# Will this change to a Trainium2 kernel pass its check?

The kernel runs 3 model parts in a row (aimv2, helium, llama1b) on the 8 cores of one Trainium2 chip. It is written with Tile and Bass and kept as a source tree under src/, which a build step joins into one file. The check builds it, runs it in the instruction-level simulator with the race detector on, and compares the outputs with a reference. The source before the change passes.

## The change

~~~diff
--- a/src/aimv2/front.py
+++ b/src/aimv2/front.py
@@ -1,13 +1,13 @@
 from src.aimv2 import attend, norm, qkv
 from src.common import pe
 def run(nc, A, L, W, R):
-    norm.gains(nc, A, L, W)
-    pe.warm(nc, A, L, 9)
+    pe.warm(nc, A, L, 13)
     factors = [norm.factor(nc, A, L, W, i) for i in range(4)]
     turned, hT = {}, {}
     def turn(i):
         turned[i] = norm.turn(nc, A, L, W, R, i, norm.rows(nc, A, L, i, factors[i]))
     turn(0)
+    norm.gains(nc, A, L, W)
     pe.warm(nc, A, L, 2)
     turn(1)
     hT[0] = norm.gain(nc, A, L, R, 0, turned[0])
--- a/src/aimv2/loads.py
+++ b/src/aimv2/loads.py
@@ -7,7 +7,7 @@
     x, ident = ins["aimv2_x"], slice(0, 128)
     W.load("consts", table[:, ident], part=A["consts"][:, ident], key="ident", queue=nc.scalar)
     for i in range(4):
-        W.load("a_x", x[config.rows_of(i):config.rows_of(i) + 128, :], part=A["a_x"][:, i, :], key=("a_x", i))
+        W.load("a_x", x[config.rows_of(i):config.rows_of(i) + 128, :], part=A["a_x"][:, i, :], key=("a_x", i), queue=nc.scalar if i % 2 else None)
     for c, g in enumerate(("aimv2_g_a", "aimv2_g_m")):
         W.load("a_g2", ins[g][:].rearrange("(p k) -> p k", k=8), part=A["a_g2"][:, c, :], key=("a_g2", c), queue=nc.scalar)
     for name in ("k", "q", "v"):
--- a/src/aimv2/mlp.py
+++ b/src/aimv2/mlp.py
@@ -22,11 +22,11 @@
         L.dve.last(A[f"a_hid{c}"], A[f"a_sil{c}"])
         L.act.last(A[f"a_sil{c}"])
         L.pe.last(A[f"a_hmT{c}"])
-def down(nc, A, L, R, name):
+def down(nc, A, L, R, name, banks):
     c, first, count = config.PARTS[name]
     w = config.PIECES[c][1]
     n = 64 // w
-    for j in range(count // n):
+    for j in banks:
         bank = R.take(nc.tensor)
         for i in range(n):
             last = pe.group(nc, A.f32(bank)[:, i * 8 * w:(i + 1) * 8 * w],
@@ -34,5 +34,5 @@
         at = L.pe.up(last)
         out = A[f"a_yp{name}"][:, :, j * n:(j + 1) * n, :].rearrange("p s c t -> p c s t")
         evac.leave(nc, A, L, R, "dve" if j % 2 else "act", bank, at, out, A.f32(bank).rearrange("p (c s t) -> p c s t", c=n, s=8))
-    L.ends(A, act=f"a_yp{name}", dve=f"a_yp{name}")
+        L.ends(A, **{"dve" if j % 2 else "act": f"a_yp{name}"})
 
--- a/src/aimv2/norm.py
+++ b/src/aimv2/norm.py
@@ -4,7 +4,7 @@
 ALU = mybir.AluOpType
 def gains(nc, A, L, W):
     W.hold(nc.vector, ("a_g2", 0), ("a_g2", 1))
-    L.dve.up(nc.vector.tensor_copy(out=A["a_g"][:, :, :], in_=A["a_g2"][:, :, :]))
+    L.dve.hold(nc.vector, L.dve.up(nc.vector.tensor_copy(out=A["a_g"][:, :, :], in_=A["a_g2"][:, :, :])))
     L.dve.last(A["a_g2"])
 def factor(nc, A, L, W, i):
     ss = A["a_ss"][:, i:i + 1]
--- a/src/aimv2/stages.py
+++ b/src/aimv2/stages.py
@@ -41,14 +41,13 @@
         L.ends(A, pe="a_wo a_mixS a_sq ones consts", act="a_xrT a_x1 a_sq a_rs eps", dve="a_xrT a_x1 a_xg a_g a_rs")
     for c in range(3):
         K.X.move(K.A[f"a_hmT{c}"][:, :, :, :], K.A[f"a_hm{c}"][:, :, :], repeat="R p k t -> S p R k t")
-    K.resume("last", h_loads.raw("v"), h_loads.output(0, 1, 2))
     with K.section("helium_fold_q") as (nc, A, L, W, R):
         fold.gains(nc, A, L, W)
         fold.chunks(nc, A, L, W, "q", range(6))
         L.ends(A, dve="h_g2 h_g")
         angles.turn(nc, A, L, R)
         pe.warm(nc, A, L, 20)
-def up(K, c, folds):
+def up(K, c, folds, *more):
     with K.section(f"aimv2_up{c}") as (nc, A, L, W, R):
         if c == 2:
             nc.scalar.preload_act_table_set("silu_and_others")
@@ -56,18 +55,23 @@
             hidden.up(nc, A, L, R, c, m)
             for name, ks in folds[m]:
                 fold.chunks(nc, A, L, W, name, ks)
+            if m == 0 and more:
+                L.pe.hold(nc.sync, 1)
+                for load in more:
+                    load(nc, A, W, K.ins)
         if c:
             nc.scalar.preload_act_table_set(norms.TABLES)
         L.ends(A, pe="a_wg a_wu")
-def down(K, name, folds=()):
+def down(K, name, banks=(0, 1), folds=()):
     c, _, count = config.PARTS[name]
     with K.section(f"aimv2_down{name}") as (nc, A, L, W, R):
-        hidden.down(nc, A, L, R, name)
+        hidden.down(nc, A, L, R, name, banks)
         for what, ks in folds:
             fold.chunks(nc, A, L, W, what, ks)
         L.ends(A, pe=f"a_wd a_hid{c}")
-    K.X.move(K.A[f"a_rp{name}"][:, :, :, :], K.A[f"a_yp{name}"][:, :, :, :].rearrange("p s k t -> p (s k t)"), "parts",
-             rearrange="R p (S k t) -> S p R k t", sizes=dict(R=8, S=8, k=count, t=config.PIECES[c][1]))
+    if banks[-1] == 1:
+        K.X.move(K.A[f"a_rp{name}"][:, :, :, :], K.A[f"a_yp{name}"][:, :, :, :].rearrange("p s k t -> p (s k t)"), "parts",
+                 rearrange="R p (S k t) -> S p R k t", sizes=dict(R=8, S=8, k=count, t=config.PIECES[c][1]))
 def close(K, c):
     names = [name for name, (piece, _, _) in config.PARTS.items() if piece == c]
     with K.section(f"aimv2_close{c}") as (nc, A, L, W, R):
--- a/src/common/norms.py
+++ b/src/common/norms.py
@@ -4,14 +4,14 @@
 TABLES = "natural_log_exp_and_others"
 EPS = {1e-5: 0, 1e-6: 1}
 def constants(nc, A, L):
+    L.dve.hold(nc.tensor, L.dve.up(nc.vector.memset(A["zeros"][:, :], 0.0)))
+    L.dve.last(A["zeros"])
     for value, c in EPS.items():
         L.pool.up(nc.gpsimd.memset(A["eps"][:, c:c + 1], value))
     L.pool.up(nc.gpsimd.memset(A["ones"][:, :], 1.0))
-    L.pool.up(nc.gpsimd.memset(A["zeros"][:, :], 0.0))
     L.pool.up(nc.gpsimd.memset(A["row1"][:, :], 1.0))
-    L.pool.last(A["eps"], A["ones"], A["zeros"], A["row1"])
+    L.pool.last(A["eps"], A["ones"], A["row1"])
     L.pool.hold(nc.scalar, L.pool.n)
-    L.pool.hold(nc.tensor, L.pool.n)
 def root(nc, A, L, sums, out, n, eps):
     rows = sums.shape[0]
     a = L.act.up(nc.scalar.activation(out=out, in_=sums, func=ACT.Ln, scale=1.0 / n, bias=A["eps"][0:rows, EPS[eps]:EPS[eps] + 1]))
--- a/src/helium/qkv.py
+++ b/src/helium/qkv.py
@@ -10,27 +10,26 @@
         out = A.f32(bank)[:, c * w:(c + 1) * w].rearrange("p (i r t) -> p r i t", r=8, t=16)
         last = pe.group(nc, out, ((A[name][:, k, at:at + 128], y[:, :, k, :].rearrange("p r (i t) -> p r i t", t=16)) for k in range(8)))
     return bank, L.pe.up(last)
-def first(nc, A, L, R, part):
-    cs = rope.tables(nc, A, L, R, part, rope.factors(nc, A, L, R, part))
+def factors(nc, A, L, R, part):
+    rope.tables(nc, A, L, R, part, rope.factors(nc, A, L, R, part))
+    L.ends(A, dve=f"h_csT h_csr{part} h_rs{part}")
+def keys(nc, A, L, R, part):
     bank, n = product(nc, A, L, R, part, 0)
-    L.dve.hold(nc.vector, cs)
-    d = rope.products(nc, A, L, part, bank, n, 0, 2)
+    rope.products(nc, A, L, part, bank, n, 0, 2)
     R.free(bank, L.dve)
-    L.ends(A, pe="h_fq h_fk", dve=f"h_csT h_csr{part}")
-    return d
-def second(nc, A, L, R, part, d=0):
+    L.ends(A, pe=f"a_yT{part} h_fq h_fk", dve=f"h_csr{part} h_qc{part}")
+def values(nc, A, L, R, part):
     w = 128 * (1 + part)
     bank, n = product(nc, A, L, R, part, 2)
-    rope.sums(nc, A, L, R, part, 0, 2, d)
-    L.dve.hold(nc.vector, d)
-    d = rope.products(nc, A, L, part, bank, n, 2, 3)
-    v = A[f"h_vb{part}"][:, :]
-    n = L.dve.up(nc.vector.tensor_tensor(out=v, in0=A.f32(bank)[:, w:2 * w], in1=A[f"h_rs{part}"][:, :], op=ALU.mult))
+    rope.products(nc, A, L, part, bank, n, 2, 3)
+    L.dve.up(nc.vector.tensor_tensor(out=A[f"h_vb{part}"][:, :], in0=A.f32(bank)[:, w:2 * w], in1=A[f"h_rs{part}"][:, :], op=ALU.mult))
     R.free(bank, L.dve)
-    rope.sums(nc, A, L, R, part, 2, 3, d)
-    L.dve.hold(nc.tensor, n)
+    L.ends(A, pe=f"a_yT{part} h_fq h_fv", dve=f"h_rs{part} h_csr{part} h_qc{part} h_vb{part}")
+def sums(nc, A, L, R, part):
+    v = A[f"h_vb{part}"]
+    for a, b in ((0, 2), (2, 3)):
+        rope.sums(nc, A, L, R, part, a, b, 0)
     evac.turned(nc, A, L, R, "act", [v[:, i * 128:(i + 1) * 128] for i in range(1 + part)], consts.get(A, "ident"),
                 128, 128, A["h_v"][:, part:2 * part + 1, :], "p (i e) -> p i e", e=128)
-    L.ends(A, pe=f"a_yT{part} h_fq h_fv h_qc{part} h_vb{part} consts", act="h_qr h_v",
-           dve=f"h_rs{part} h_csr{part} h_qc{part} h_vb{part}")
+    L.ends(A, pe=f"h_qc{part} h_vb{part} consts", act="h_qr h_v")
 
--- a/src/helium/stages.py
+++ b/src/helium/stages.py
@@ -6,16 +6,18 @@
     with K.section("helium_scout") as (nc, A, L, W, R):
         scouting.run(nc, A, L, R)
     K.X.move(K.A["h_scoutA"][:, :, :, :], K.A["h_scout"][:, :, :], repeat="R p h t -> S p R h t")
-def project(K, p):
-    with K.section(f"helium_qkv{p}") as (nc, A, L, W, R):
-        qkv.second(nc, A, L, R, p, qkv.first(nc, A, L, R, p))
-def project_first(K):
-    with K.section("helium_kq1") as (nc, A, L, W, R):
-        qkv.first(nc, A, L, R, 1)
-        L.ends(A, pe="a_yT1", dve="h_rs1 h_qc1")
-def project_second(K):
-    with K.section("helium_qv1") as (nc, A, L, W, R):
-        qkv.second(nc, A, L, R, 1)
+def factors(K, p):
+    with K.section(f"helium_factors{p}") as (nc, A, L, W, R):
+        qkv.factors(nc, A, L, R, p)
+def keys(K, p):
+    with K.section(f"helium_keys{p}") as (nc, A, L, W, R):
+        qkv.keys(nc, A, L, R, p)
+def values(K, p):
+    with K.section(f"helium_values{p}") as (nc, A, L, W, R):
+        qkv.values(nc, A, L, R, p)
+def sums(K, p):
+    with K.section(f"helium_sums{p}") as (nc, A, L, W, R):
+        qkv.sums(nc, A, L, R, p)
 def touch(K):
     with K.section("helium_touch") as (nc, A, L, W, R):
         scouting.touch(nc, A, L)
--- a/src/llama1b/project.py
+++ b/src/llama1b/project.py
@@ -13,16 +13,18 @@
     L.dve.up(nc.vector.tensor_reduce(out=A["l_s16"][:, :], in_=A["l_sq"][:, :, :].rearrange("p j b -> p b j"), axis=X, op=ALU.add))
     L.ends(A, act="h_x3A l_sq", dve="h_x3A l_h l_g l_sq l_s16")
 def run(nc, A, L, R):
-    other = R.take(nc.tensor)
+    bank, other = R.keep(R.take(nc.tensor)), R.take(nc.tensor)
+    def product(name, first, width):
+        return pe.group(nc, A.f32(bank)[0:16, first:first + width], ((A["l_h"][:, j, :], A[name][:, j, :]) for j in range(16)))
+    product("l_wk", 256, 64)
+    product("l_wv", 320, 64)
     ss = A.f32(other)[0:16, 0:1]
     n = L.pe.up(nc.tensor.matmul(ss, A["l_s16"][:, :], A["l_ones"][:, :], start=True, stop=True))
+    L.pe.up(product("l_wq", 0, 256))
     L.pe.hold(nc.scalar, n)
-    n = norms.root(nc, A, L, ss, A["l_rs"][:, :], 2048, config.EPS)
+    norms.root(nc, A, L, ss, A["l_rs"][:, :], 2048, config.EPS)
     R.free(other, L.act)
-    bank = R.take(nc.tensor)
-    for name, cols in (("l_wk", slice(256, 320)), ("l_wv", slice(320, 384)), ("l_wq", slice(0, 256))):
-        last = pe.group(nc, A.f32(bank)[0:16, cols], ((A["l_h"][:, j, :], A[name][:, j, :]) for j in range(16)))
-    q = L.pe.up(last)
+    L.pe.last(A.banks[bank])
     L.ends(A, pe="l_h l_wq l_wk l_wv l_s16 l_ones", act="l_rs eps")
-    return bank, q, n
+    return bank
 
--- a/src/llama1b/rope.py
+++ b/src/llama1b/rope.py
@@ -2,9 +2,7 @@
 from src.common import consts, evac
 from src.llama1b import config
 ALU = mybir.AluOpType
-def turn(nc, A, L, R, bank, q, rs):
-    L.pe.hold(nc.vector, q)
-    L.act.hold(nc.vector, rs)
+def turn(nc, A, L, R, bank):
     psum, a, b = A.f32(bank)[0:16, :], A["l_a"], A["l_b"]
     x = psum[:, 0:320].rearrange("p (h c e) -> p h c e", h=5, c=2)
     def table(name, c):
--- a/src/llama1b/stages.py
+++ b/src/llama1b/stages.py
@@ -22,7 +22,10 @@
         L.dve.hold(nc.gpsimd, 1)
 def project(K):
     with K.section("llama1b_project") as (nc, A, L, W, R):
-        rope.turn(nc, A, L, R, *projections.run(nc, A, L, R))
+        K.held = projections.run(nc, A, L, R)
+def turn(K):
+    with K.section("llama1b_rope") as (nc, A, L, W, R):
+        rope.turn(nc, A, L, R, K.held)
 def place(K):
     with K.section("llama1b_place") as (nc, A, L, W, R):
         rope.place(nc, A, L, R)
--- a/src/schedule.py
+++ b/src/schedule.py
@@ -13,66 +13,76 @@
     with K.exchanges():
         aimv2.attention(K)
         aimv2.output(K)
-        aimv2.up(K, 0, ((("q", (6,)),), (("q", (7,)),), (("k", (0, 1)),)))
-        aimv2.down(K, "0", (("k", (2, 3)),))
+        aimv2.up(K, 0, ((("q", (6,)),), (("q", (7,)),), (("k", (0, 1)),)), h_loads.raw("v"), h_loads.output(0, 1, 2))
+        aimv2.down(K, "0", folds=(("k", (2, 3)),))
         K.resume("parts", h_loads.output(3), l_loads.weights("k", "v"))
         aimv2.up(K, 1, ((("k", (4, 5, 6)),), (("k", (7,)), ("v", (0, 1))), (("v", (2, 3, 4)),)))
         aimv2.close(K, 0)
-        aimv2.down(K, "10")
+        aimv2.down(K, "10", (0,))
         aimv2.factor(K, 0)
-        aimv2.down(K, "11", (("v", (5, 6, 7)),))
+        aimv2.down(K, "10", (1,))
+        aimv2.down(K, "11", folds=(("v", (5, 6, 7)),))
         helium.touch(K)
         K.resume("parts", l_loads.weights("q"))
         aimv2.up(K, 2, ((), (), ()))
         helium.scout(K)
         aimv2.close(K, 1)
-        aimv2.down(K, "2")
+        aimv2.down(K, "2", (0,))
         aimv2.factor(K, 1)
+        aimv2.down(K, "2", (1,))
         llama.tables(K)
         helium.residual(K, (0,))
         helium.answer(K)
         K.resume("last", l_loads.cache("K"), l_loads.cache("V"), l_loads.output)
-        helium.project(K, 0)
+        helium.factors(K, 0)
+        helium.keys(K, 0)
+        helium.values(K, 0)
+        helium.factors(K, 1)
+        helium.sums(K, 0)
+        helium.keys(K, 1)
         helium.scores(K, 0)
+        helium.values(K, 1)
+        llama.gain(K)
+        llama.project(K)
         helium.divide(K, 0)
         helium.turn_weights(K, 0)
         helium.mix(K, 0)
-        helium.project_first(K)
-        llama.gain(K)
+        llama.turn(K)
+        llama.pairs(K, "K", (0,))
+        llama.keys(K, range(0, 4))
+        helium.sums(K, 1)
+        llama.place(K)
+        llama.pairs(K, "K", (1,))
+        llama.keys(K, range(4, 8))
+        llama.scores(K)
+        helium.scores(K, 1)
         helium.send(K, 0)
-        llama.project(K)
-        helium.project_second(K)
-        llama.pairs(K, "K")
-        llama.keys(K, range(0, 8))
-        llama.place(K)
-        llama.scores(K)
-        for i in (1, 2):
-            helium.scores(K, i)
+        llama.exponents(K)
         helium.divide(K, 1)
+        helium.scores(K, 2)
+        llama.divide(K)
         helium.turn_weights(K, 1)
-        llama.exponents(K)
-        helium.divide(K, 2)
-        llama.pairs(K, "V", (0,))
-        llama.divide(K)
+        llama.turn_weights(K)
         helium.mix(K, 1)
         helium.send(K, 1)
+        for c in (0, 1):
+            llama.pairs(K, "V", (c,))
+        helium.divide(K, 2)
+        llama.mix(K)
         helium.turn_weights(K, 2)
-        llama.turn_weights(K)
-        llama.pairs(K, "V", (1,))
         helium.mix(K, 2)
         helium.send(K, 2)
-        llama.mix(K)
+        llama.output(K)
+        helium.residual(K, (1, 2))
+        helium.output(K, 0)
+        store_block(K, outs, 0, 2)
         aimv2.close(K, 2)
-        helium.residual(K, (1, 2))
-        llama.output(K)
-        helium.output(K, 0)
         aimv2.rows(K)
         for c in range(3):
             aimv2.result(K, c)
         for i in range(4):
             rows = slice(i * 128, (i + 1) * 128)
             store(K, outs[0][rows, :], K.A["a_y0A"][:, i, :])
-        store_block(K, outs, 0, 2)
         helium.output(K, 1)
         helium.output(K, 2)
         store_block(K, outs, 1)
~~~

## Review

The diff makes llama1b/project.py keep a PSUM bank through R.keep and A.banks, hands it over as K.held, and removes waits in llama1b/rope.py. Where are the keep, take, free, last, ends, hold and resume functions defined?

~~~text
$ grep -rnE 'def (keep|take|free|last|ends|hold|up|section|resume|exchanges|move|load|raw|leave|warm)\b|banks|^class ' src
src/aimv2/stages.py:51:def up(K, c, folds):
src/aimv2/norm.py:20:    banks = []
src/aimv2/norm.py:25:        banks.append((bank, L.pe.up(last)))
src/aimv2/norm.py:26:    return banks
src/aimv2/norm.py:27:def gain(nc, A, L, R, i, banks):
src/aimv2/norm.py:28:    for g, (bank, at) in enumerate(banks):
src/aimv2/mlp.py:6:def up(nc, A, L, R, c, m):
src/aimv2/mlp.py:8:    banks = []
src/aimv2/mlp.py:12:        banks.append((bank, L.pe.up(pe.group(nc, out, ((A[name][:, k, at:at + w], hT[:, :, k, :]) for k in range(8))))))
src/aimv2/mlp.py:14:    L.pe.hold(nc.scalar, banks[0][1])
src/aimv2/mlp.py:15:    s = L.act.up(nc.scalar.activation(out=sil, in_=A.f32(banks[0][0])[0:w, 0:n], func=ACT.Silu))
src/aimv2/mlp.py:16:    R.free(banks[0][0], L.act)
src/aimv2/mlp.py:17:    L.pe.hold(nc.vector, banks[1][1])
src/aimv2/mlp.py:19:    L.dve.up(nc.vector.tensor_tensor(out=A[f"a_hid{c}"][0:w, m, :], in0=sil, in1=A.f32(banks[1][0])[0:w, 0:n], op=ALU.mult))
src/aimv2/mlp.py:20:    R.free(banks[1][0], L.dve)
src/aimv2/front.py:14:    first = qkv.banks(nc, R)
src/aimv2/front.py:23:    second = qkv.banks(nc, R)
src/aimv2/attend.py:12:    L.dve.last(A.banks[bank])
src/aimv2/qkv.py:4:def banks(nc, R):
src/aimv2/qkv.py:16:def leave(nc, A, L, R, held, h, name, on, at):
src/common/kit.py:4:class Kit:
src/common/kit.py:14:    def exchanges(self):
src/common/kit.py:18:    def warm(self, count):
src/common/kit.py:21:    def resume(self, group, *loads):
src/common/kit.py:29:    def section(self, name):
src/common/arena.py:9:class Arena:
src/common/arena.py:12:        self.banks = [nc.alloc_psum_tensor(f"bank{i}", (128, 512), F32) for i in range(8)]
src/common/arena.py:33:        return self.banks[b][:, :]
src/common/arena.py:35:        return self.banks[b][:, :].bitcast(BF)
src/common/stream.py:1:class Stream:
src/common/stream.py:8:    def load(self, name, src, part=None, key=None, queue=None):
src/common/stream.py:22:    def hold(self, engine, *keys):
src/common/lanes.py:2:class Lane:
src/common/lanes.py:5:    def up(self, ins, by=1):
src/common/lanes.py:9:    def hold(self, engine, n):
src/common/lanes.py:13:    def last(self, *tensors):
src/common/lanes.py:15:class Lanes:
src/common/lanes.py:22:    def ends(self, A, **names):
src/common/lanes.py:27:    def section(self, name):
src/common/evac.py:9:def leave(nc, A, L, R, on, bank, at, out, in_, scale=1.0):
(79 lines in all)
~~~

The grep placed the bank memory in src/common/arena.py, where eight PSUM banks are allocated, the lanes in src/common/lanes.py, and sections and resume in src/common/kit.py; it did not show the definition of keep or take. How does arena.py place SBUF tiles and how does it let tiles share bytes?

~~~text
$ cat -n src/common/arena.py | sed -n '1,60p'
1	from src.common import layout
2	from src.common.dtypes import BF, F32
3	BASE = 16512
4	def width(shape, dtype):
5	    n = 2 if dtype == BF else 4
6	    for s in shape[1:]:
7	        n *= s
8	    return (n + 31) // 32 * 32
9	class Arena:
10	    def __init__(self, nc):
11	        self.nc, self.end, self.t, self.ready = nc, BASE, {}, {}
12	        self.banks = [nc.alloc_psum_tensor(f"bank{i}", (128, 512), F32) for i in range(8)]
13	    def place(self, name, shape, dtype=BF):
14	        t = self.nc.alloc_sbuf_tensor_at(name, tuple(shape), dtype, offset=self.end)
15	        self.end += width(shape, dtype)
16	        self.t[name] = t
17	        return t
18	    def plan(self, *tables):
19	        todo = {name: (shape, dtype) for table in tables for name, shape, dtype in table}
20	        for generations in layout.REGIONS:
21	            start = top = self.end
22	            for names in generations:
23	                self.end = start
24	                for name in names:
25	                    self.place(name, *todo.pop(name))
26	                top = max(top, self.end)
27	            self.end = top
28	        for name, (shape, dtype) in todo.items():
29	            self.place(name, shape, dtype)
30	    def __getitem__(self, name):
31	        return self.t[name]
32	    def f32(self, b):
33	        return self.banks[b][:, :]
34	    def bf16(self, b):
35	        return self.banks[b][:, :].bitcast(BF)
~~~

Arena.plan takes layout.REGIONS: the generations of a region start at one offset, so tiles of different generations can share bytes. The diff spreads the uses of h_qc0, h_vb0, h_rs0 and a_yp2 over more sections. Which generations do the regions in src/common/layout.py list?

~~~text
$ grep -rnE . src/common/layout.py
1:REGIONS = (
2:    (("a_x", "a_hs", "a_hT", "a_wq", "a_wk", "a_wv", "a_qT", "a_kT", "a_v", "a_mixT"),
3:     ("a_sil0", "a_sil1", "a_sil2", "a_hid0", "a_hid1", "a_hid2", "l_K2", "l_V", "l_wq", "l_wk", "l_wv")),
4:    (("a_p",), ("a_yp0", "a_yp2"), ("a_rows0", "a_rows2")),
5:    (("a_pT",), ("a_yp10", "a_yp11"), ("a_rows1",)),
6:    (("a_wo",), ("l_KT", "l_wo")),
7:    (("h_wq", "h_wk", "h_wv"),
8:     ("h_qc0", "h_vb0", "h_qc1", "h_vb1", "h_qr", "h_p0", "h_p1", "h_p2", "l_pT", "l_dg", "l_vx", "l_M", "l_kn", "l_a", "l_b")),
9:    (("l_K",), ("h_pT1", "h_pT2", "l_p")),
10:    (("a_wg", "a_wu", "a_wd"), ("l_V20", "l_V21", "l_qk", "l_v", "h_rs1", "h_csr1"), ("l_y2",)),
11:    (("a_x1", "a_xg"), ("l_yp",)),
12:    (("h_cs", "h_cs2"), ("h_rs0", "h_csr0", "s_qc", "s_qr", "s_vb", "s_v", "s_p", "s_pT", "s_stat")),
13:)
~~~

In layout.py line 11 a_x1 and a_xg share bytes with l_yp; line 10 puts l_y2 in a later generation of the region of h_rs1, h_csr1 and l_qk, and line 9 puts h_pT1 over l_K. The diff moves llama.output before aimv2.close(K, 2). Where are a_x1, a_xg, l_yp and l_y2 read, written and ended?

~~~text
$ grep -rnE 'a_x1|a_xg|l_yp|l_y2|a_yp|a_rows|a_rp' src
src/aimv2/stages.py:41:        L.ends(A, pe="a_wo a_mixS a_sq ones consts", act="a_xrT a_x1 a_sq a_rs eps", dve="a_xrT a_x1 a_xg a_g a_rs")
src/aimv2/stages.py:69:    K.X.move(K.A[f"a_rp{name}"][:, :, :, :], K.A[f"a_yp{name}"][:, :, :, :].rearrange("p s k t -> p (s k t)"), "parts",
src/aimv2/stages.py:91:    y0, rows, (first, w) = K.A["a_y0A"], K.A[f"a_rows{c}"], config.PIECES[c]
src/aimv2/output.py:20:    x1 = A["a_x1"][:, ks, :]
src/aimv2/output.py:26:    L.dve.up(nc.vector.tensor_tensor(out=A["a_xg"][:, ks, :], in0=x1, in1=A["a_g"][:, 1, ks].unsqueeze(2).to_broadcast((128, 4, 64)),
src/aimv2/output.py:43:    n = L.dve.up(nc.vector.tensor_tensor(out=A[f"a_hm{c}"][:, :, :], in0=A["a_xg"][:, :, first:first + w],
src/aimv2/mlp.py:35:        out = A[f"a_yp{name}"][:, :, j * n:(j + 1) * n, :].rearrange("p s c t -> p c s t")
src/aimv2/mlp.py:37:    L.ends(A, act=f"a_yp{name}", dve=f"a_yp{name}")
src/aimv2/close.py:12:    n = L.pe.up(pe.group(nc, out, ((consts.get(A, "ident"), A[f"a_rp{name}"][:, r, :, :]) for r in range(8))))
src/aimv2/close.py:13:    L.pe.last(A[f"a_rp{name}"])
src/aimv2/close.py:15:    n = L.dve.up(nc.vector.tensor_tensor(out=A[f"a_y{c}"][:, ks, :], in0=out, in1=A["a_x1"][:, ks, at:at + w], op=ALU.add))
src/aimv2/close.py:17:    L.dve.last(A[f"a_y{c}"], A["a_x1"])
src/aimv2/close.py:41:        evac.leave(nc, A, L, R, "dve" if h else "act", bank, at, A[f"a_rows{c}"][:, h * 512:(h + 1) * 512], A.f32(bank)[0:w, :])
src/aimv2/close.py:42:    L.ends(A, pe=f"a_y{c} consts", act=f"a_rows{c}", dve=f"a_rows{c}")
src/aimv2/plan.py:11:    ("a_xrT", (128, 8, 64), BF), ("a_x1", (128, 8, 64), F32), ("a_sq", (128, 8, 64), BF), ("a_xg", (128, 8, 64), F32),
src/aimv2/plan.py:18:        (f"a_y{_c}", (128, 8, _w), BF), (f"a_rows{_c}", (_w, 1024), BF),
src/aimv2/plan.py:24:    TENSORS += [(f"a_yp{_n}", (128, 8, _k, config.PIECES[_c][1]), BF), (f"a_rp{_n}", (128, 8, _k, config.PIECES[_c][1]), BF)]
src/aimv2/plan.py:26:RECEIVED = ("a_mixS", "a_hmT0", "a_hmT1", "a_hmT2", "a_rp0", "a_rp10", "a_rp11", "a_rp2", "a_yT0", "a_yT1", "a_yrsA0", "a_yrsA1", "a_y0A")
src/schedule.py:81:        store(K, outs[2][:, :], K.A["l_y2"][:, :])
src/common/layout.py:4:    (("a_p",), ("a_yp0", "a_yp2"), ("a_rows0", "a_rows2")),
src/common/layout.py:5:    (("a_pT",), ("a_yp10", "a_yp11"), ("a_rows1",)),
src/common/layout.py:10:    (("a_wg", "a_wu", "a_wd"), ("l_V20", "l_V21", "l_qk", "l_v", "h_rs1", "h_csr1"), ("l_y2",)),
src/common/layout.py:11:    (("a_x1", "a_xg"), ("l_yp",)),
src/llama1b/stages.py:47:    K.X.to_first(K.A["l_rp"][:, :], lambda r: [(K.A["l_rp"][16 * r:16 * r + 16, :], K.A["l_yp"][:, :])])
src/llama1b/output.py:6:                     16, 512, A["l_yp"][:, cols])
src/llama1b/output.py:7:    L.ends(A, pe="l_M l_wo", act="l_yp", dve="l_yp")
src/llama1b/output.py:25:        evac.leave(nc, A, L, R, "dve" if n % 2 else "act", bank, at, A["l_y2"][:, cols], out)
src/llama1b/output.py:26:    L.ends(A, pe="l_rp consts", act="l_y2", dve="l_y2")
src/llama1b/plan.py:12:    ("l_dg", (64, 64), BF), ("l_M", (128, 2, 16), BF), ("l_yp", (16, 2048), BF), ("l_rp", (128, 2048), BF), ("l_y2", (16, 2048), BF),
~~~

src/aimv2/output.py line 26 reads a_x1 through x1, close.py line 15 reads a_x1 and llama1b/output.py writes l_yp, whose 4096 bytes per partition cover the 2048 of a_x1 on 16 partitions by plan.py. Hazard one: l_yp written over a_x1 before close 2 reads a_x1. Which columns of a_x1 does close.py read, and what waits does it have?

~~~text
$ cat -n src/aimv2/close.py | sed -n '1,44p'
1	from concourse import mybir
2	from src.aimv2 import config
3	from src.common import consts, evac, norms, pe
4	from src.helium import config as helium
5	ALU = mybir.AluOpType
6	ACT = mybir.ActivationFunctionType
7	def reduce(nc, A, L, R, name):
8	    c, first, count = config.PARTS[name]
9	    at, w = config.PIECES[c]
10	    bank, ks = R.take(nc.tensor), slice(first, first + count)
11	    out = A.f32(bank)[:, 0:128].rearrange("p (k t) -> p k t", k=count)
12	    n = L.pe.up(pe.group(nc, out, ((consts.get(A, "ident"), A[f"a_rp{name}"][:, r, :, :]) for r in range(8))))
13	    L.pe.last(A[f"a_rp{name}"])
14	    L.pe.hold(nc.vector, n)
15	    n = L.dve.up(nc.vector.tensor_tensor(out=A[f"a_y{c}"][:, ks, :], in0=out, in1=A["a_x1"][:, ks, at:at + w], op=ALU.add))
16	    R.free(bank, L.dve)
17	    L.dve.last(A[f"a_y{c}"], A["a_x1"])
18	    return n
19	def squares(nc, A, L, name, at):
20	    c, first, count = config.PARTS[name]
21	    ks = slice(first, first + count)
22	    L.dve.hold(nc.scalar, at)
23	    return L.act.up(nc.scalar.activation(out=A[f"a_ysq{c}"][:, ks, :], in_=A[f"a_y{c}"][:, ks, :], func=ACT.Square))
24	def factor(nc, A, L, R, c, at):
25	    L.act.hold(nc.tensor, at)
26	    bank, sq = R.take(nc.tensor), A[f"a_ysq{c}"]
27	    s = A.f32(bank)[0:1, 0:config.PIECES[c][1]]
28	    L.pe.hold(nc.scalar, L.pe.up(pe.group(nc, s, ((A["ones"][:, 0:1], sq[:, k, :]) for k in range(8)))))
29	    norms.root(nc, A, L, s, A[f"a_yrs{c}"][:, :], 1024, helium.EPS)
30	    R.free(bank, L.act)
31	    L.ends(A, pe=f"a_ysq{c} ones", act=f"a_ysq{c} a_yrs{c} eps")
32	def rows(nc, A, L, R, c):
33	    w, n = config.PIECES[c][1], {}
34	    for h in range(2):
35	        bank = R.take(nc.tensor)
36	        for k in range(8):
37	            last = nc.tensor.matmul(A.f32(bank)[0:w, k::8], A[f"a_y{c}"][:, k, :], consts.get(A, "ident")[:, h * 64:(h + 1) * 64],
38	                                    start=True, stop=True)
39	        n[h] = bank, L.pe.up(last)
40	    for h, (bank, at) in n.items():
41	        evac.leave(nc, A, L, R, "dve" if h else "act", bank, at, A[f"a_rows{c}"][:, h * 512:(h + 1) * 512], A.f32(bank)[0:w, :])
42	    L.ends(A, pe=f"a_y{c} consts", act=f"a_rows{c}", dve=f"a_rows{c}")
~~~

The a_x1 reader in close.py and the l_yp writer in llama1b/output.py are known by line. What does kit.py do at a section's entry and exit?

~~~text
$ cat -n src/common/kit.py | sed -n '1,60p'
1	from contextlib import contextmanager
2	from concourse.mybir import EngineType as E
3	from src.common import arena, consts, exchange, lanes, pe, ring, stream
4	class Kit:
5	    def __init__(self, tc, ins, tables, received):
6	        self.tc, self.nc, self.ins, self.received = tc, tc.nc, ins, received
7	        self.A = arena.Arena(self.nc)
8	        self.A.plan(*tables)
9	        self.table = self.nc.inline_tensor(consts.table(), "consts")
10	        self.L = lanes.Lanes(tc, 12)
11	        self.W, self.R = stream.Stream(self.nc, self.A, self.L), ring.Ring(self.A, range(7))
12	        self.X, self.pid, self.held = None, None, None
13	    @contextmanager
14	    def exchanges(self):
15	        ordered = {E.PE, E.DVE, E.Pool, E.SP}
16	        with self.tc.manual_schedule(engines=ordered), exchange.opened(self.tc, [self.A[n][:] for n in self.received], 28) as self.X:
17	            yield
18	    def warm(self, count):
19	        with self.section("warm") as (nc, A, L, W, R):
20	            pe.warm(nc, A, L, count)
21	    def resume(self, group, *loads):
22	        self.X.settle(group)
23	        with self.section("resume") as (nc, A, L, W, R):
24	            L.pool.hold(nc.sync, L.pool.up(nc.gpsimd.memset(A["tick"][:, :], 0.0)))
25	            L.pool.last(A["tick"])
26	            for load in loads:
27	                load(nc, A, W, self.ins)
28	    @contextmanager
29	    def section(self, name):
30	        with self.L.section(name):
31	            self.W.open()
32	            self.R.open()
33	            self.A.ready.clear()
34	            yield self.nc, self.A, self.L, self.W, self.R
~~~

Kit.py shows PE, DVE, Pool and SP in manual order, with A.ready cleared at each section; close.py line 15 reads a_x1 columns at:at+w on DVE and close.py shows no wait on l_yp. What do lanes.py section, ends and last hand to Tile?

~~~text
$ cat -n src/common/lanes.py | sed -n '1,60p'
1	from contextlib import contextmanager
2	class Lane:
3	    def __init__(self, home, name):
4	        self.home, self.sem, self.n, self.seen = home, home.tc.alloc_semaphore(name), 0, {}
5	    def up(self, ins, by=1):
6	        ins.then_inc(self.sem, by)
7	        self.n += by
8	        return self.n
9	    def hold(self, engine, n):
10	        if n > self.seen.get(engine.engine, 0):
11	            engine.wait_ge(self.sem, n)
12	            self.seen[engine.engine] = n
13	    def last(self, *tensors):
14	        self.home.done.setdefault((self.sem, self.n), []).extend(t[:] for t in tensors)
15	class Lanes:
16	    def __init__(self, tc, loads):
17	        self.tc, self.done = tc, None
18	        self.pe, self.act, self.dve, self.pool = (Lane(self, n) for n in ("pe", "act", "dve", "pool"))
19	        self.loads = [Lane(self, f"load{i}") for i in range(loads)]
20	    def engine(self, nc, on):
21	        return (nc.vector, self.dve) if on == "dve" else (nc.scalar, self.act)
22	    def ends(self, A, **names):
23	        for lane, text in names.items():
24	            if text:
25	                getattr(self, lane).last(*(A[name] for name in text.split()))
26	    @contextmanager
27	    def section(self, name):
28	        lanes = [self.pe, self.act, self.dve, self.pool, *self.loads]
29	        for lane in lanes:
30	            lane.n, lane.seen = 0, {}
31	        self.done = {}
32	        with self.tc.tile_critical(name=name, done=self.done):
33	            yield
34	            for lane in lanes:
35	                if lane.n:
36	                    self.done.setdefault((lane.sem, lane.n), [])
37	        self.done = None
~~~

Lanes.py hands every section's done table to tc.tile_critical, and close.py's a_x1 read lies in such a section. Nothing there shows the outcome of reading bytes written through another tensor. Does lib/concourse name a check on unwritten or foreign SBUF memory, at build or simulation?

~~~text
$ grep -rnE '(uninit|unwritten|never written|stale|overwritten|another tensor|alias|poison|shadow|owner)' lib/concourse
(library or docs, not printed)
~~~

The grep pointed to lib/concourse/tile_rust.pyi line 474 for a shadow memory and lines 1074 to 1076 for counts of tensor alias pairs and alias hazards; it did not show a simulator check on foreign bytes. What do the lines around 1076 say about tensors that share an address?

~~~text
$ cat -n lib/concourse/tile_rust.pyi | sed -n '1045,1105p'
(library or docs, not printed)
~~~

tile_rust.pyi lines 1070 to 1076 describe hazards between hand-placed SBUF tensors sharing bytes being ordered; it did not say which value a misplaced reader gets or whether a check stops it. Which lib lines name a read of uninitialized bytes or of bytes last written through a different tensor?

~~~text
$ grep -rnE '(read(s|ing)? .{0,60}(uninitiali[sz]ed|unwritten|different tensor|other tensor|another tensor|never wrote|no longer)|[Uu]ninitiali[sz]edRead|last written (by|through)|(different|another|other) tensor('"'"'s)? (name|wrote|write|owns|bytes))' lib/concourse
(library or docs, not printed)
~~~

lib/concourse/bass_interp_rust.pyi lines 461 to 462 say the interpreter raises by default when bytes read were last written through another tensor. That makes the a_x1 order decisive. Which parts does aimv2.close(K, 2) reduce in src/aimv2/stages.py, and what stands between them?

~~~text
$ cat -n src/aimv2/stages.py | sed -n '50,100p'
50	        pe.warm(nc, A, L, 20)
51	def up(K, c, folds):
52	    with K.section(f"aimv2_up{c}") as (nc, A, L, W, R):
53	        if c == 2:
54	            nc.scalar.preload_act_table_set("silu_and_others")
55	        for m in range(3):
56	            hidden.up(nc, A, L, R, c, m)
57	            for name, ks in folds[m]:
58	                fold.chunks(nc, A, L, W, name, ks)
59	        if c:
60	            nc.scalar.preload_act_table_set(norms.TABLES)
61	        L.ends(A, pe="a_wg a_wu")
62	def down(K, name, folds=()):
63	    c, _, count = config.PARTS[name]
64	    with K.section(f"aimv2_down{name}") as (nc, A, L, W, R):
65	        hidden.down(nc, A, L, R, name)
66	        for what, ks in folds:
67	            fold.chunks(nc, A, L, W, what, ks)
68	        L.ends(A, pe=f"a_wd a_hid{c}")
69	    K.X.move(K.A[f"a_rp{name}"][:, :, :, :], K.A[f"a_yp{name}"][:, :, :, :].rearrange("p s k t -> p (s k t)"), "parts",
70	             rearrange="R p (S k t) -> S p R k t", sizes=dict(R=8, S=8, k=count, t=config.PIECES[c][1]))
71	def close(K, c):
72	    names = [name for name, (piece, _, _) in config.PARTS.items() if piece == c]
73	    with K.section(f"aimv2_close{c}") as (nc, A, L, W, R):
74	        for name in names:
75	            at = closing.reduce(nc, A, L, R, name)
76	            if c < 2:
77	                closing.squares(nc, A, L, name, at)
78	        L.ends(A, pe="consts", act=f"a_ysq{c}" if c < 2 else "")
79	    if c < 2:
80	        K.X.move(K.A[f"a_yT{c}"][:, :, :, :], K.A[f"a_y{c}"][:, :, :], repeat="R p k t -> S p R k t")
81	def factor(K, c):
82	    with K.section(f"aimv2_factor{c}") as (nc, A, L, W, R):
83	        closing.factor(nc, A, L, R, c, 0)
84	    K.X.move(K.A[f"a_yrsA{c}"][:, :, :], K.A[f"a_yrs{c}"][:, :], repeat="R p t -> S p R t")
85	def rows(K):
86	    K.X.settle("parts")
87	    for c in range(3):
88	        with K.section(f"aimv2_rows{c}") as (nc, A, L, W, R):
89	            closing.rows(nc, A, L, R, c)
90	def result(K, c):
91	    y0, rows, (first, w) = K.A["a_y0A"], K.A[f"a_rows{c}"], config.PIECES[c]
92	    blocks = [config.rows_of(i) // 128 for i in range(first // 16, (first + w) // 16)]
93	    def pairs(r):
94	        return [(y0[16 * r:16 * r + 16, b, :], rows[16 * i:16 * i + 16, :]) for i, b in enumerate(blocks)]
95	    K.X.to_first(y0[:, blocks[0]:blocks[-1] + 1, :], pairs)
~~~

Stages.py lines 72 to 75 reduce each part of piece 2, with no squares, so the a_x1 read stands in close 2. Hazard two stays: the bank that llama1b/project.py keeps across helium sections. How do keep, take, free and open in src/common/ring.py, imported by kit.py line 3, treat a kept bank?

~~~text
$ grep -rnE . src/common/ring.py
1:class Ring:
2:    def __init__(self, A, banks):
3:        self.A, self.banks, self.at, self.credit, self.kept = A, banks, 0, {}, set()
4:    def open(self):
5:        self.credit = {}
6:    def take(self, engine):
7:        while self.banks[self.at % len(self.banks)] in self.kept:
8:            self.at += 1
9:        bank = self.banks[self.at % len(self.banks)]
10:        self.at += 1
11:        if bank in self.credit:
12:            lane, n = self.credit.pop(bank)
13:            lane.hold(engine, n)
14:        return bank
15:    def keep(self, bank):
16:        self.kept.add(bank)
17:        return bank
18:    def free(self, bank, lane):
19:        self.kept.discard(bank)
20:        self.credit[bank] = (lane, lane.n)
21:        lane.last(self.A.banks[bank])
~~~

ring.py lines 7 to 8 make take skip a kept bank and line 19 releases it in free; the free in llama1b/rope.py was not read and stays open. The a_x1 hazard is settled by printed lines, as the write of l_yp now precedes the read in close 2. Does the check stop on a read of bytes that are now l_yp's?

## Verdict

1. The change splits helium and llama sections, keeps a PSUM bank, moves raw loads, and moves llama.output ahead of aimv2.close(K, 2) in src/schedule.py.
2. layout.py line 11 gives a_x1 with a_xg, and l_yp, one region; arena.py lines 22 to 25 start both generations at one offset. plan.py gives a_x1 8*64 F32 = 2048 bytes per partition, and l_yp 2048 BF = 4096 bytes on 16 partitions, so l_yp covers all of a_x1 there.
3. Before, aimv2.close(K, 2) stood ahead of llama.output, so close.py line 15 read a_x1 before l_yp was written (llama1b/output.py lines 6 to 7).
4. Now l_yp is written first. Stages.py lines 72 to 75 run reduce for the parts of piece 2, and its DVE add reads a_x1 at those columns. PE and DVE keep program order in manual_schedule (kit.py lines 15 to 16). tile_rust.pyi lines 1070 to 1076 count hazards that were ordered between SBUF tensors placed by hand on shared bytes under different names, which likely fixes the wrong order: l_yp, then a_x1.
5. The interpreter's documented default raises on reading bytes last written through another tensor, so a bad read outweighs silently wrong values.
6. Kept bank: ring.py lines 7 to 8 skip it; its free in rope.turn, the waits dropped there, the dropped settle of "last" and the new sync wait in up were not followed and stay open, at lower weight.

Forecast: bad read.

## The check

~~~text
tile_stack_aimv2_helium_llama1b.py: 47 modules, 1538 lines
E   concourse.bass_interp.WorkerFailure: Worker process crashed during simulation: 3 (exit code 1), 5 (exit code 1), 7 (exit code 1)
E   Worker 3 raised RuntimeError: Attempt to read data for sbuf tensor timed_kernel/a_x1_159 (id: 71) accessed memory that's potentially conflicting with
E     - timed_kernel/l_yp_161 (debug: Some(OpDebugInfo(OpDebugInfoData { op_name: None, tensorizer_id: None, filename: Some("tile_stack_aimv2_helium_llama1b.py"), lineno: Some(708), bass_funcname: Some("common_arena__Arena.place"), kernel_name: Some("test_tile_stack_aimv2_helium_llama1b:timed_kernel"), 
E    [len(self.mem_ids) = 167]
E   caused by RuntimeError: in instruction I-2601: OpDebugInfo(OpDebugInfoData { op_name: None, tensorizer_id: None, filename: Some("tile_stack_aimv2_helium_llama1b.py"), lineno: Some(162), bass_funcname: Some("aimv2_close__reduce"), kernel_name: Some("test_tile_stack_aimv2_helium_llama1b:timed_kernel"), 
E   (The other workers' errors are in this exception's `raised`, and on stderr.)
1 failed
~~~

## Finding the cause

The run raised the read of a_x1 in aimv2_close__reduce as conflicting with l_yp, the predicted bad read. Src/ now holds the changed order. Which sections stand between llama.mix and aimv2.close(K, 2) in src/schedule.py?

~~~text
$ cat -n src/schedule.py | sed -n '10,89p'
10	def run(tc, ins, outs):
11	    K = kit.Kit(tc, ins, (consts.TENSORS, a_plan.TENSORS, h_plan.TENSORS, l_plan.TENSORS),
12	                a_plan.RECEIVED + h_plan.RECEIVED + l_plan.RECEIVED)
13	    with K.exchanges():
14	        aimv2.attention(K)
15	        aimv2.output(K)
16	        aimv2.up(K, 0, ((("q", (6,)),), (("q", (7,)),), (("k", (0, 1)),)), h_loads.raw("v"), h_loads.output(0, 1, 2))
17	        aimv2.down(K, "0", folds=(("k", (2, 3)),))
18	        K.resume("parts", h_loads.output(3), l_loads.weights("k", "v"))
19	        aimv2.up(K, 1, ((("k", (4, 5, 6)),), (("k", (7,)), ("v", (0, 1))), (("v", (2, 3, 4)),)))
20	        aimv2.close(K, 0)
21	        aimv2.down(K, "10", (0,))
22	        aimv2.factor(K, 0)
23	        aimv2.down(K, "10", (1,))
24	        aimv2.down(K, "11", folds=(("v", (5, 6, 7)),))
25	        helium.touch(K)
26	        K.resume("parts", l_loads.weights("q"))
27	        aimv2.up(K, 2, ((), (), ()))
28	        helium.scout(K)
29	        aimv2.close(K, 1)
30	        aimv2.down(K, "2", (0,))
31	        aimv2.factor(K, 1)
32	        aimv2.down(K, "2", (1,))
33	        llama.tables(K)
34	        helium.residual(K, (0,))
35	        helium.answer(K)
36	        K.resume("last", l_loads.cache("K"), l_loads.cache("V"), l_loads.output)
37	        helium.factors(K, 0)
38	        helium.keys(K, 0)
39	        helium.values(K, 0)
40	        helium.factors(K, 1)
41	        helium.sums(K, 0)
42	        helium.keys(K, 1)
43	        helium.scores(K, 0)
44	        helium.values(K, 1)
45	        llama.gain(K)
46	        llama.project(K)
47	        helium.divide(K, 0)
48	        helium.turn_weights(K, 0)
49	        helium.mix(K, 0)
50	        llama.turn(K)
51	        llama.pairs(K, "K", (0,))
52	        llama.keys(K, range(0, 4))
53	        helium.sums(K, 1)
54	        llama.place(K)
55	        llama.pairs(K, "K", (1,))
56	        llama.keys(K, range(4, 8))
57	        llama.scores(K)
58	        helium.scores(K, 1)
59	        helium.send(K, 0)
60	        llama.exponents(K)
61	        helium.divide(K, 1)
62	        helium.scores(K, 2)
63	        llama.divide(K)
64	        helium.turn_weights(K, 1)
65	        llama.turn_weights(K)
66	        helium.mix(K, 1)
67	        helium.send(K, 1)
68	        for c in (0, 1):
69	            llama.pairs(K, "V", (c,))
70	        helium.divide(K, 2)
71	        llama.mix(K)
72	        helium.turn_weights(K, 2)
73	        helium.mix(K, 2)
74	        helium.send(K, 2)
75	        llama.output(K)
76	        helium.residual(K, (1, 2))
77	        helium.output(K, 0)
78	        store_block(K, outs, 0, 2)
79	        aimv2.close(K, 2)
80	        aimv2.rows(K)
81	        for c in range(3):
82	            aimv2.result(K, c)
83	        for i in range(4):
84	            rows = slice(i * 128, (i + 1) * 128)
85	            store(K, outs[0][rows, :], K.A["a_y0A"][:, i, :])
86	        helium.output(K, 1)
87	        helium.output(K, 2)
88	        store_block(K, outs, 1)
89	        llama.total(K)
~~~

Schedule.py line 75 puts llama.output before line 79 close 2, with residual, helium.output and a store between. Keeping that order calls for l_yp and a_x1 on different bytes; one way is another place for the 4096 bytes of l_yp. What shapes does src/llama1b/plan.py give the tiles of the layout regions?

~~~text
$ grep -rnE '\(f?"[a-z]+_[A-Za-z0-9{}_]+", \(' src/llama1b/plan.py
4:    ("l_wq", (128, 16, 256), BF), ("l_wk", (128, 16, 64), BF), ("l_wv", (128, 16, 64), BF), ("l_wo", (128, 2, 2048), BF),
5:    ("l_g2", (8, 256), BF), ("l_g", (128, 16), BF), ("l_cs", (16, 2, 32), BF), ("l_cos", (16, 2, 32), F32), ("l_sin", (16, 2, 32), F32),
6:    ("l_K", (128, 16, 4, 64), BF), ("l_V", (128, 16, 4, 64), BF), ("l_K2", (128, 8, 4, 2, 64), BF), ("l_V20", (128, 4, 4, 2, 64), BF),
7:    ("l_V21", (128, 4, 4, 2, 64), BF),
8:    ("l_KT", (128, 8, 512), BF), ("l_h", (128, 16, 16), BF), ("l_sq", (128, 16, 16), F32), ("l_s16", (128, 16), F32),
9:    ("l_ones", (128, 1), F32), ("l_rs", (16, 1), F32), ("l_a", (16, 5, 2, 32), F32), ("l_b", (16, 5, 2, 32), F32),
10:    ("l_qk", (16, 5, 64), BF), ("l_v", (16, 64), BF), ("l_Q", (128, 8 * config.PITCH), BF), ("l_kn", (128, 8), BF),
11:    ("l_vx", (64, 2, 64), BF), ("l_stat", (64, 8), F32), ("l_p", (64, 512), BF), ("l_pT", (128, 4, 64), BF),
12:    ("l_dg", (64, 64), BF), ("l_M", (128, 2, 16), BF), ("l_yp", (16, 2048), BF), ("l_rp", (128, 2048), BF), ("l_y2", (16, 2048), BF),
~~~

The other generations of the shared regions hold helium and aimv2 tiles, and the size of each region is set by its largest generation. What shapes does src/aimv2/plan.py give its tiles?

~~~text
$ grep -rnE '\(f?"[a-z]+_[A-Za-z0-9{}_]+", \(' src/aimv2/plan.py
4:    ("a_x", (128, 4, 1024), BF), ("a_xr", (64, 1024), BF), ("a_g2", (128, 2, 8), BF), ("a_g", (128, 2, 8), F32),
5:    ("a_wq", (128, 8, 128), BF), ("a_wk", (128, 8, 128), BF), ("a_wv", (128, 8, 128), BF),
6:    ("a_wo", (128, 8, 1024), BF), ("a_wg", (128, 8, 352), BF), ("a_wu", (128, 8, 352), BF), ("a_wd", (128, 3, 1024), BF),
7:    ("a_ss", (128, 8), F32), ("a_junk", (128, 1024), BF), ("a_hs", (128, 4, 1024), BF), ("a_hT", (128, 8, 512), BF),
8:    ("a_qT", (128, 512), BF), ("a_kT", (128, 512), BF), ("a_v", (128, 4, 128), BF),
9:    ("a_stat", (128, 4, 3), F32), ("a_p", (128, 4, 512), BF), ("a_pT", (128, 4, 512), BF),
10:    ("a_mixT", (128, 512), BF), ("a_mixS", (128, 8, 64), BF),
11:    ("a_xrT", (128, 8, 64), BF), ("a_x1", (128, 8, 64), F32), ("a_sq", (128, 8, 64), BF), ("a_xg", (128, 8, 64), F32),
12:    ("a_rs", (128, 64), F32),
16:        (f"a_hm{_c}", (128, 8, _w), BF), (f"a_hmT{_c}", (128, 8, 8, _w), BF),
17:        (f"a_sil{_c}", (128, 3, 8 * _w), BF), (f"a_hid{_c}", (128, 3, 8 * _w), BF),
18:        (f"a_y{_c}", (128, 8, _w), BF), (f"a_rows{_c}", (_w, 1024), BF),
21:        TENSORS += [(f"a_ysq{_c}", (128, 8, _w), BF), (f"a_yrs{_c}", (1, _w), F32),
22:                    (f"a_yT{_c}", (128, 8, 8, _w), BF), (f"a_yrsA{_c}", (1, 8, _w), F32)]
24:    TENSORS += [(f"a_yp{_n}", (128, 8, _k, config.PIECES[_c][1]), BF), (f"a_rp{_n}", (128, 8, _k, config.PIECES[_c][1]), BF)]
25:TENSORS += [("a_y0A", (128, 4, 1024), BF)]
~~~

Helium tiles also stand in the regions and in the memory outside them, which bears on where l_yp could stand. What shapes does src/helium/plan.py give its tiles?

~~~text
$ grep -rnE '\(f?"[a-z]+_[A-Za-z0-9{}_]+", \(' src/helium/plan.py
3:    ("h_wq", (128, 2, 8, 256), BF), ("h_wk", (128, 2, 8, 128), BF), ("h_wv", (128, 2, 8, 128), BF), ("h_wo", (128, 16, 256), BF),
4:    ("h_g2", (128, 2, 8), BF), ("h_g", (128, 2, 2, 8), F32),
5:    ("h_fq", (128, 8, 256), BF), ("h_fk", (128, 8, 128), BF), ("h_fv", (128, 8, 128), BF),
6:    ("h_cs", (128, 2, 3, 64), BF), ("h_cs2", (128, 2, 3, 64, 2), BF), ("h_csT", (128, 2, 384), BF),
7:    ("s_qc", (128, 2, 64), BF), ("s_qr", (128, 64), BF), ("s_vb", (128, 32), BF), ("s_v", (32, 128), BF),
8:    ("s_p", (32, 32), BF), ("s_pT", (32, 32), BF), ("s_stat", (32, 3), F32),
9:    ("h_qr", (128, 3, 384), BF), ("h_v", (128, 3, 128), BF),
10:    ("h_scout", (128, 2, 16), BF), ("h_scoutA", (128, 8, 2, 16), BF), ("h_x3", (128, 2, 16), BF), ("h_x3A", (128, 8, 2, 16), BF),
14:    TENSORS += [(f"h_rs{_p}", (128, _n), F32), (f"h_csr{_p}", (128, 2, _n), F32), (f"h_qc{_p}", (128, 2, 3, _n), BF), (f"h_vb{_p}", (128, _n), BF)]
17:    TENSORS += [(f"h_stat{_i}", (128, 3, 2), F32), (f"h_p{_i}", (128, 2, _n), BF), (f"h_pT{_i}", (128, _i + 1, 2, 128), BF),
18:                (f"h_x2{_i}", (128, 2, 128), BF), (f"h_mix{_i}", (128, 2, 128), BF), (f"h_mixA{_i}", (128, 8, 2, 128), BF),
19:                (f"h_y1{_i}", (128, 256), BF), (f"h_y1A{_i}", (128, 8, 256), BF)]
~~~

The plan tables gave the sizes: in layout.py line 10 the first generation takes 17408 bytes (5632 + 5632 + 6144), and the second takes 12032 with a width of 256 for h_rs1 and h_csr1, a width likely but not printed. Does the kernel pass with l_yp moved to the end of that second generation, keeping the new order?

The message names a read of a_x1 in aimv2_close__reduce whose bytes conflict with l_yp. Layout.py line 11 makes (a_x1, a_xg) and (l_yp) two generations of one region, so l_yp starts at the address of a_x1 and covers its 2048 bytes on 16 partitions. Close.py line 15 still adds a_x1 in close 2. The change moved llama.output(K), the writer of l_yp, to line 75 of src/schedule.py, ahead of aimv2.close(K, 2) on line 79; before it came after. The bytes were thus last written through l_yp when the DVE add read them. At the end of the second generation of line 10, l_yp lies over a_wd, whose last section, aimv2.down(K, "2", (1,)), stands on line 32, long before line 75.

~~~diff
--- a/src/common/layout.py
+++ b/src/common/layout.py
@@ -7,8 +7,8 @@
     (("h_wq", "h_wk", "h_wv"),
      ("h_qc0", "h_vb0", "h_qc1", "h_vb1", "h_qr", "h_p0", "h_p1", "h_p2", "l_pT", "l_dg", "l_vx", "l_M", "l_kn", "l_a", "l_b")),
     (("l_K",), ("h_pT1", "h_pT2", "l_p")),
-    (("a_wg", "a_wu", "a_wd"), ("l_V20", "l_V21", "l_qk", "l_v", "h_rs1", "h_csr1"), ("l_y2",)),
-    (("a_x1", "a_xg"), ("l_yp",)),
+    (("a_wg", "a_wu", "a_wd"), ("l_V20", "l_V21", "l_qk", "l_v", "h_rs1", "h_csr1", "l_yp"), ("l_y2",)),
+    (("a_x1", "a_xg"),),
     (("h_cs", "h_cs2"), ("h_rs0", "h_csr0", "s_qc", "s_qr", "s_vb", "s_v", "s_p", "s_pT", "s_stat")),
 )
 
~~~

The kernel likely passes: a_x1 keeps its own bytes until close 2, the regions do not grow, and l_yp ends at 16128 of 17408 bytes of its region if the part 1 width is 256. A second, independent fault of the change stays possible, since the bank release and the settle were not followed.

~~~text
tile_stack_aimv2_helium_llama1b.py: 47 modules, 1538 lines
Relative error of output 0 in the simulator: 3.955e-03
Relative error of output 1 in the simulator: 6.253e-03
Relative error of output 2 in the simulator: 7.592e-03
1 passed
~~~

## Why

In src/common/layout.py, (a_x1, a_xg) and (l_yp) were two generations of one region, so src/common/arena.py started l_yp at the address of a_x1. The change moved llama.output(K), which writes l_yp, ahead of aimv2.close(K, 2), whose reduce in src/aimv2/close.py line 15 still adds a_x1. The run of the changed kernel stopped in aimv2_close__reduce on a read of a_x1 reported as potentially conflicting with l_yp. With the changed schedule kept, moving only l_yp to the place behind h_csr1 made the check pass, which isolates the shared bytes as the cause. In these runs, l_yp on the bytes of a_x1 held while llama.output came after close 2 and failed when it came before, and the early llama.output held once l_yp lay on other bytes.

Read before the verdict: src/common/arena.py:1-60, src/aimv2/close.py:1-44, src/common/kit.py:1-60, src/common/lanes.py:1-60, lib/concourse/tile_rust.pyi:1045-1105, src/aimv2/stages.py:50-100.
